# Will this change to a Trainium2 kernel pass its check?

The kernel runs 3 model parts in a row (gpt2xl, stablelm, starcoder3) on the 8 cores of one Trainium2 chip. It is written with Tile and Bass and kept as a source tree under src/, which a build step joins into one file. The check builds it, runs it in the instruction-level simulator with the race detector on, and compares the outputs with a reference. The source before the change passes.

## The change

~~~diff
--- a/src/gpt2xl/norm2.py
+++ b/src/gpt2xl/norm2.py
@@ -17,10 +17,8 @@
     ps = flip.transposes(m, s, m.xhat2, [(128 * k, c.krows(k)) for k in range(c.KT)], banks, 9, *ready)
     ps = [(t.rearrange("p (h t) -> p h t", h=2), mark, bank) for t, mark, bank in ps]
     flip.scaled(m, s, ps, lambda k: m.h2own[0:c.krows(k), :, k, :], gains, biases, pad)
-    return ready
-def with_bias(m, s, ready):
+def with_bias(m, s):
     m.pool.settle()
-    m.pool.wait(*ready)
     mark = m.pool.tick(m.nc.gpsimd.tensor_tensor(m.xres, m.xres, m.rowd, ALU.add))
     s.last(m.pool, m.xres, m.rowd)
     return mark
--- a/src/schedule.py
+++ b/src/schedule.py
@@ -45,10 +45,10 @@
         mixT = project.turned(m, s, m.bank[0:2])
         pads.repeated(m, s)
         mark = project.multiply(m, s, mixT, m.bank[2:6])
-        ready = norm2.run(m, s, mark, m.bank[6:8] + m.bank[0:2])
-        norm2.with_bias(m, s, ready)
+        norm2.run(m, s, mark, m.bank[6:8] + m.bank[0:2])
     exchanges.gather_h2(m, x)
     with section(m, "keys") as s:
+        norm2.with_bias(m, s)
         keys3.turn(m, s, m.bank[2:6])
 def gpt2xl_up(m):
     def loads_of_the_next(mark):
@@ -120,32 +120,32 @@
     return ready
 def starcoder3(m, x):
     ready = stablelm_down(m, x)
+    down2.scatter(m, x, 1)
     with section(m, "project3") as s:
         h3 = enter3.turn(m, s, ready, m.bank[0])
         warm.keep(m, s, m.bank[7], 6)
         project3.run(m, s, h3, m.bank[1])
         output3.residual(m, s)
-        warm.keep(m, s, m.bank[7], 16)
     project3.scatter(m, x)
-    down2.scatter(m, x, 1)
+    with section(m, "finish2") as s:
+        for n in range(4):
+            down2.finish(m, s, n, m.bank[2 + n])
+        warm.keep(m, s, m.bank[7], 6)
+    down2.send(m, x)
+    down2.store(m)
     with section(m, "attend3") as s:
         past, new = m.bank[1:3], m.bank[3]
         turned = rotary3.key(m, s)
         views, marks = scores3.past_scores(m, s, rotary3.query(m, s, m.bank[0]), past)
         new_mark = scores3.new_scores(m, s, rotary3.key_columns(m, s, m.bank[4], turned), new)
-        down2.finish(m, s, 0, m.bank[5])
-        down2.finish(m, s, 1, m.bank[6])
+        warm.keep(m, s, m.bank[7], 2)
         mark = scores3.minus_max(m, s, views, marks, new_mark, new, past, m.bank[0])
         warm.keep(m, s, m.bank[7], 2)
         marks = scores3.exponentials(m, s, views, mark, new, past)
-        down2.finish(m, s, 2, m.bank[6])
-        down2.finish(m, s, 3, m.bank[7])
+        warm.keep(m, s, m.bank[7], 4)
         values3.run(m, s, marks, m.bank[4], m.bank[5])
+        warm.keep(m, s, m.bank[7], 12)
     values3.gather(m, x)
-    down2.send(m, x)
-    with section(m, "wait3") as s:
-        warm.keep(m, s, m.bank[7], 16)
-    down2.store(m)
     with section(m, "output3") as s:
         output3.run(m, s, m.bank[6])
     output3.send(m, x)
~~~

## Review

This look reads the first 80 lines of src/schedule.py to learn where each section opens and closes, and which calls stand around the moved norm2 calls.

~~~text
$ cat -n src/schedule.py | sed -n '1,80p'
1	from concourse import mybir
2	from src.common import consts, exchange, warm
3	from src.common.lines import section
4	from src.common.stream import tiled
5	from src.gpt2xl import attention, down, exchanges, finish, front, loads, norm2, pads, project, up, vectors
6	from src.gpt2xl import config as c1
7	from src.stablelm import config as c2
8	from src.stablelm import down as down2
9	from src.stablelm import enter as enter2
10	from src.stablelm import hidden as hidden2
11	from src.starcoder3 import constants as constants3
12	from src.starcoder3 import enter as enter3
13	from src.starcoder3 import keys as keys3
14	from src.starcoder3 import output as output3
15	from src.starcoder3 import project as project3
16	from src.starcoder3 import rotary as rotary3
17	from src.starcoder3 import scores as scores3
18	from src.starcoder3 import values as values3
19	def weights(m, s, names, *after):
20	    for dst, name in names:
21	        m.stream.load(s, dst, tiled(dst, m.ins[name]), *after)
22	def prologue(m):
23	    front.start(m)
24	    vectors.first(m)
25	    consts.make(m)
26	    scratch = m.mixT.rearrange("p k t -> p (k t)")
27	    consts.pick(m, scratch[:, 0:128].rearrange("p (r a) -> p r a", r=8))
28	    constants3.pick8(m, scratch[0:64, 128:192].rearrange("p (r a) -> p r a", r=8))
29	    constants3.make(m)
30	    pads.first(m)
31	def gpt2xl_attention(m, x):
32	    state = ({}, {}, {})
33	    attention.run_a(m, state)
34	    exchanges.scatter_mix(m, x, 0)
35	    with section(m, "own") as s:
36	        constants3.signed_sine(m, s)
37	        pads.later(m, s)
38	        project.residual(m, s)
39	    attention.run_b(m, state)
40	    exchanges.scatter_mix(m, x, 1)
41	    with section(m, "b_down") as s:
42	        loads.bias_down(m, s)
43	def gpt2xl_middle(m, x):
44	    with section(m, "project") as s:
45	        mixT = project.turned(m, s, m.bank[0:2])
46	        pads.repeated(m, s)
47	        mark = project.multiply(m, s, mixT, m.bank[2:6])
48	        ready = norm2.run(m, s, mark, m.bank[6:8] + m.bank[0:2])
49	        norm2.with_bias(m, s, ready)
50	    exchanges.gather_h2(m, x)
51	    with section(m, "keys") as s:
52	        keys3.turn(m, s, m.bank[2:6])
53	def gpt2xl_up(m):
54	    def loads_of_the_next(mark):
55	        weights(m, s, [(m.wd2, "stablelm_w_down")], mark)
56	        keys3.load(m, s, m.V3, "v_past")
57	        hidden2.weights(m, s)
58	    with section(m, "up0") as s:
59	        up.run(m, s, 0, m.bank[0:4], loads_of_the_next)
60	    with section(m, "up1") as s:
61	        up.run(m, s, 1, m.bank[0:4])
62	def block(m, x, b, banks, before=None):
63	    with section(m, f"down{b}") as s:
64	        if before:
65	            before(s)
66	        down.run(m, s, b, banks)
67	    exchanges.scatter_part(m, x, b)
68	def gpt2xl_down(m, x):
69	    low, high = m.bank[0:4], m.bank[4:8]
70	    for b in range(3):
71	        block(m, x, b, (high, low)[b % 2])
72	    centred = {}
73	    def sums(s):
74	        mark = finish.run(m, s, (0, 1), low, c2.STATS, enter2.statistics(m, s))
75	        centred[0] = enter2.centre(m, s, mark)
76	    block(m, x, 3, low, sums)
77	    with section(m, "turn2") as s:
78	        enter2.turn(m, s, centred[0], m.bank[0])
79	    enter2.gather(m, x)
80	    enter3.gather_residual(m, x)
~~~

The lines showed section "project" at 44 to 49 and "keys" at 51 and 52, with exchanges.gather_h2 between them. This look reads lines 80 to 159 of src/schedule.py: what follows the moved down2 calls?

~~~text
$ cat -n src/schedule.py | sed -n '80,159p'
80	    enter3.gather_residual(m, x)
81	    exchanges.send_y0(m, x, 0)
82	    block(m, x, 4, high)
83	    exchanges.store_y0(m, 0)
84	    block(m, x, 5, low)
85	def stablelm_up(m, x):
86	    with section(m, "hidden_a") as s:
87	        for f in range(3):
88	            hidden2.run(m, s, f, m.bank[4 + 2 * (f % 2):6 + 2 * (f % 2)])
89	    with section(m, "finish_b") as s:
90	        finish.run(m, s, (2, 3, 4, 5), m.bank[0:4], c1.CHUNKS)
91	    exchanges.send_y0(m, x, 1)
92	    with section(m, "hidden_b") as s:
93	        names = ((m.w3[:, :, 0:384], "w_q"), (m.w3[:, :, 384:416], "w_k"), (m.w3[:, :, 416:448], "w_v"))
94	        weights(m, s, [(t, "starcoder3_" + name) for t, name in names])
95	        wide = lambda name: m.ins["starcoder3_" + name][None, :].partition_broadcast(24)
96	        m.stream.load(s, m.b3w, [(m.b3w[:, a:a + n], wide(name)) for a, name, n in ((0, "b_q", 384), (384, "b_k", 32), (416, "b_v", 32))])
97	        m.stream.load(s, m.bo3w, [(m.bo3w, wide("b_o"))])
98	        for f in range(3, c2.FT):
99	            hidden2.run(m, s, f, m.bank[4 + 2 * (f % 2):6 + 2 * (f % 2)])
100	        down2.pad(m, s)
101	def stablelm_down(m, x):
102	    for n in range(4):
103	        with section(m, f"down2_{n}") as s:
104	            if not n:
105	                weights(m, s, [(m.wo3, "starcoder3_w_o")])
106	            down2.chunk(m, s, 0, n, m.bank[n])
107	        if n % 2:
108	            enter3.gather_parts(m, x, n // 2)
109	    down2.scatter(m, x, 0)
110	    with section(m, "rows3") as s:
111	        m.act.tick(m.nc.scalar.activation(m.warm, m.minus_half, mybir.ActivationFunctionType.Exp))
112	        s.last(m.act, m.warm, m.minus_half)
113	        for n in range(4):
114	            down2.chunk(m, s, 1, n, m.bank[4 + n])
115	        mark = enter3.rows(m, s, m.bank[0:4])
116	        m.sp.wait(mark)
117	        ready = enter3.centre(m, s, mark)
118	        warm.keep(m, s, m.bank[7], 10)
119	    exchanges.store_y0(m, 1)
120	    return ready
121	def starcoder3(m, x):
122	    ready = stablelm_down(m, x)
123	    with section(m, "project3") as s:
124	        h3 = enter3.turn(m, s, ready, m.bank[0])
125	        warm.keep(m, s, m.bank[7], 6)
126	        project3.run(m, s, h3, m.bank[1])
127	        output3.residual(m, s)
128	        warm.keep(m, s, m.bank[7], 16)
129	    project3.scatter(m, x)
130	    down2.scatter(m, x, 1)
131	    with section(m, "attend3") as s:
132	        past, new = m.bank[1:3], m.bank[3]
133	        turned = rotary3.key(m, s)
134	        views, marks = scores3.past_scores(m, s, rotary3.query(m, s, m.bank[0]), past)
135	        new_mark = scores3.new_scores(m, s, rotary3.key_columns(m, s, m.bank[4], turned), new)
136	        down2.finish(m, s, 0, m.bank[5])
137	        down2.finish(m, s, 1, m.bank[6])
138	        mark = scores3.minus_max(m, s, views, marks, new_mark, new, past, m.bank[0])
139	        warm.keep(m, s, m.bank[7], 2)
140	        marks = scores3.exponentials(m, s, views, mark, new, past)
141	        down2.finish(m, s, 2, m.bank[6])
142	        down2.finish(m, s, 3, m.bank[7])
143	        values3.run(m, s, marks, m.bank[4], m.bank[5])
144	    values3.gather(m, x)
145	    down2.send(m, x)
146	    with section(m, "wait3") as s:
147	        warm.keep(m, s, m.bank[7], 16)
148	    down2.store(m)
149	    with section(m, "output3") as s:
150	        output3.run(m, s, m.bank[6])
151	    output3.send(m, x)
152	def phase(m, sems, outs, *stages):
153	    with exchange.opened(m, outs, sems) as cc:
154	        x = exchange.Phase(m, cc)
155	        for stage in stages:
156	            stage(m, x)
157	        assert x.used == sems
158	def run(m):
159	    prologue(m)
~~~

The first lines showed that norm2.with_bias takes ready from norm2.run inside section "project". This look reads src/gpt2xl/norm2.py: which tiles does with_bias read and write, and what does the dropped wait on ready order?

~~~text
$ cat -n src/gpt2xl/norm2.py | sed -n '1,60p'
1	from concourse import mybir
2	from src.common import flip, norm
3	from src.gpt2xl import config as c
4	from src.gpt2xl.norm1 import columns
5	ALU = mybir.AluOpType
6	CUT = 900
7	def run(m, s, stats_mark, banks):
8	    st, mv = m.st[0][0:c.ROWS, :, :], m.mv[0][0:c.ROWS, :]
9	    mark = norm.aggregate(m, s, st, mv, 4, stats_mark)
10	    root, mark = norm.scales(m, s, mv, c.EPS, mark)
11	    ready = [norm.centred(m, s, line, m.xhat2[:, a:b], m.xres[:, a:b], mv, one)
12	             for line, a, b, one in ((m.dve, 0, CUT, root), (m.act, CUT, c.D, mark))]
13	    m.pool.wait(mark)
14	    pad = m.pool.tick(m.nc.gpsimd.memset(m.h2own[64:128, :, 12, :], 0.0))
15	    s.last(m.pool, m.h2own)
16	    gains, biases = columns(m, 30, 43)
17	    ps = flip.transposes(m, s, m.xhat2, [(128 * k, c.krows(k)) for k in range(c.KT)], banks, 9, *ready)
18	    ps = [(t.rearrange("p (h t) -> p h t", h=2), mark, bank) for t, mark, bank in ps]
19	    flip.scaled(m, s, ps, lambda k: m.h2own[0:c.krows(k), :, k, :], gains, biases, pad)
20	    return ready
21	def with_bias(m, s, ready):
22	    m.pool.settle()
23	    m.pool.wait(*ready)
24	    mark = m.pool.tick(m.nc.gpsimd.tensor_tensor(m.xres, m.xres, m.rowd, ALU.add))
25	    s.last(m.pool, m.xres, m.rowd)
26	    return mark
~~~

The first lines showed that down2 is imported from src.stablelm in src/schedule.py line 8. This look reads src/stablelm/down.py: what do scatter, finish, send and store read, write, wait on and increment?

~~~text
$ cat -n src/stablelm/down.py | sed -n '1,80p'
1	from concourse import mybir
2	from src.common import flip, gemm
3	from src.common.consts import rows_of
4	from src.stablelm import config as c
5	ALU = mybir.AluOpType
6	OWN = slice(64, 96)
7	def chunk(m, s, j, n, bank):
8	    a, rows = 512 * n, 64 if j else 128
9	    ps = bank.f32[0:rows, :]
10	    pairs = [(m.hid2[0:c.frows(f), f, 128 * j:128 * j + rows], m.wd2[0:c.frows(f), f, a:a + 512]) for f in range(c.FT)]
11	    out = m.part2[2][0:rows, a:a + 512] if j else m.part2[n // 2][:, a % 1024:a % 1024 + 512]
12	    flip.copied(m, s, (m.dve, m.act)[n % 2], out, ps, gemm.chain(m, s, ps, bank, pairs), bank)
13	def pad(m, s):
14	    m.pool.settle()
15	    m.pool.tick(m.nc.gpsimd.memset(m.part2[2][64:128, :], 0.0))
16	    s.last(m.pool, m.part2[2])
17	def scatter(m, x, j):
18	    for n in range(2) if not j else (2,):
19	        out = m.recv2[0][:, 1024 * n:1024 * n + 1024] if not j else m.recv2[1]
20	        x.scatter(out, m.part2[n], "R (S a) n -> S (R a) n")
21	def finish(m, s, n, bank):
22	    nc, a, y, one = m.nc, 512 * n, m.y0[OWN, :], m.ident[OWN, OWN]
23	    ps, cut = bank.f32[OWN, :], min(512, c.DIN - 512 * n)
24	    m.pe.wait(*bank.freed)
25	    for j in range(2):
26	        nc.tensor.matmul(ps, rows_of(m, 16 * j, 32), m.recv2[j][:, a:a + 512], start=not j, stop=False)
27	    if cut < 512:
28	        nc.tensor.matmul(ps[:, cut:512], one, y[:, 0:512 - cut], start=False, stop=False)
29	    m.act.wait(m.pe.tick(nc.tensor.matmul(ps[:, 0:cut], one, y[:, a:a + cut], start=False, stop=True)))
30	    bank.freed = (m.act.tick(nc.scalar.copy(m.y1[OWN, a:a + 512], ps)),)
31	    s.last(m.pe, bank.f32, m.pick, m.ident, m.y0, *m.recv2)
32	    s.last(m.act, bank.f32, m.y1)
33	def send(m, x):
34	    x.gather(m.y1all, m.y1[OWN, :], "R (j a) n -> S (j R a) n", j=2)
35	def store(m):
36	    m.nc.sync.dma_start(m.outs[1], m.y1all[0:192, :], cond=m.pid == 0, max_dma_last_dim=2048)
~~~

The change drops the wait of gpsimd on norm.centred, which reads m.xres at norm2.py lines 11 and 12, and moves the add to section "keys". This look reads src/common/lines.py: what do section, last, settle and tick order between sections?

~~~text
$ cat -n src/common/lines.py | sed -n '1,80p'
1	from contextlib import contextmanager
2	class Line:
3	    def __init__(self, m, name, engine, step=1):
4	        self.name, self.e, self.sem, self.step = name, engine, m.tc.alloc_semaphore("line_" + name), step
5	        self.n, self.seen, self.part = 0, {}, None
6	    def tick(self, inst):
7	        inst.then_inc(self.sem, self.step)
8	        self.n += self.step
9	        return self, self.n, self.part
10	    def wait(self, *marks):
11	        for mark in marks:
12	            if mark is None or mark[2] != self.part or self.seen.get(mark[0].name, 0) >= mark[1]:
13	                continue
14	            self.seen[mark[0].name] = mark[1]
15	            self.e.wait_ge(mark[0].sem, mark[1])
16	    def mark(self):
17	        return self, self.n, self.part
18	    def settle(self):
19	        self.wait(self.mark())
20	class Section:
21	    def __init__(self, m, serial):
22	        self.m, self.ends, self.serial = m, {}, serial
23	    def last(self, line, *tensors):
24	        for t in tensors:
25	            name = t.tensor.name
26	            self.ends.setdefault(name, [self.m.arena.whole[name], {}])[1][line.name] = (line, line.n)
27	    def fill(self, done):
28	        for t, by in self.ends.values():
29	            for line, n in by.values():
30	                done.setdefault((line.sem, n), []).append(t)
31	        for line in self.m.lines:
32	            if line.n:
33	                done.setdefault((line.sem, line.n), [])
34	@contextmanager
35	def section(m, name):
36	    done, s = {}, Section(m, m.sections)
37	    m.sections += 1
38	    for line in m.lines:
39	        line.n, line.seen, line.part = 0, {}, s.serial
40	    with m.tc.tile_critical(name=name, done=done):
41	        yield s
42	        s.fill(done)
43	def make(m):
44	    nc = m.nc
45	    m.sections = 0
46	    m.pe, m.act, m.dve, m.pool, m.sp = (
47	        Line(m, n, e) for n, e in (("pe", nc.tensor), ("act", nc.scalar), ("dve", nc.vector), ("pool", nc.gpsimd), ("sp", nc.sync)))
48	    m.lines = [m.pe, m.act, m.dve, m.pool, m.sp]
~~~

The lines of src/stablelm/down.py showed that scatter and send go through an exchange object and finish through bank.freed. This look reads src/common/exchange.py: which semaphore and order does each exchange use, and how are they counted in Phase?

~~~text
$ cat -n src/common/exchange.py | sed -n '1,80p'
1	from concourse import mybir
2	from concourse.replica_groups import get_cc_xor_peer_info
3	CHIP = [list(range(8))]
4	class Phase:
5	    def __init__(self, m, cc):
6	        self.m, self.cc, self.used = m, cc, 0
7	    def slot(self):
8	        self.used += 1
9	        return self.cc.sems[self.used - 1]
10	    def gather(self, out, src, pattern, **sizes):
11	        sem = self.slot()
12	        inc = self.cc.remote_dma_broadcast_einops(out, src, remote_sem=sem, repeat=pattern, sizes=sizes)
13	        self.cc.wait_inc(sem, inc, acquire=[out])
14	    def scatter(self, out, src, pattern, **sizes):
15	        sem = self.slot()
16	        inc = self.cc.remote_dma_broadcast_einops(out, src, remote_sem=sem, rearrange=pattern, sizes=sizes)
17	        self.cc.wait_inc(sem, inc, acquire=[out])
18	    def to_rank0(self, out, src):
19	        cc, sem, m = self.cc, self.slot(), self.m
20	        peers = [get_cc_xor_peer_info(rank, rank) for rank in range(1, 8)]
21	        for arm in m.tc.SwitchCoreId([mybir.EngineType.Pool]):
22	            rank = arm.logical % 8
23	            if rank:
24	                peer = get_cc_xor_peer_info(arm.logical, rank, node_id_4=arm.node_id_4)
25	                cc.remote_dma(out[rank], src, remote_sem=sem, pid=peer.peer_pid, routing_id=peer.peer_routing_id,
26	                              dma_engine_mask=peer.peer_dma_mask)
27	            else:
28	                cc.wait_entry_barrier(synchronizes=[out])
29	                cc.wait_inc(sem, sum(p.peer_dma_mask.bit_count() for p in peers), acquire=[out])
30	        m.nc.sync.dma_start(out[0], src)
31	def opened(m, outs, sems):
32	    return m.tc.collective(replica_groups=CHIP, sems=sems, shared_outs=outs)
~~~

The lines of src/stablelm/down.py showed m.y1, m.y1all, m.recv2 and m.y0 in finish, send and store. This look searches src/ for y1all, recv2, y1, part2, recvp3, b3w and xres: where are they allocated, and where else are they read or written?

~~~text
$ grep -rnE 'y1all|recv2|\by1\b|part2|recvp3|\.b3w|xres' src
src/starcoder3/project.py:8:    m.dve.wait(m.dve.tick(m.nc.vector.tensor_tensor(m.q3, low, m.b3w, ALU.add)))
src/starcoder3/project.py:11:    s.last(m.dve, m.q3, m.b3w, bank.f32)
src/starcoder3/plan.py:43:    m.b3w = p("b3w", "F", 17792, [24, 448])
src/starcoder3/enter.py:7:    x.gather(m.p16[n], m.part2[n][1:33:2, :], "R p n -> S (R p) n")
src/starcoder3/enter.py:8:    x.gather(m.p8[n], m.part2[n][33:49:2, :], "R p n -> S (R p) n")
src/schedule.py:96:        m.stream.load(s, m.b3w, [(m.b3w[:, a:a + n], wide(name)) for a, name, n in ((0, "b_q", 384), (384, "b_k", 32), (416, "b_v", 32))])
src/schedule.py:170:    phase(m, 13, [*m.p16, *m.p8, *m.recv2, m.q72, m.kn, m.vn, m.mixall, m.y1all, m.y2], starcoder3)
src/common/tables.py:17:    m.y1all = m.nc.dram_tensor("y1all", [256, 2048], BF16)[:, :]
src/gpt2xl/norm2.py:11:    ready = [norm.centred(m, s, line, m.xhat2[:, a:b], m.xres[:, a:b], mv, one)
src/gpt2xl/norm2.py:24:    mark = m.pool.tick(m.nc.gpsimd.tensor_tensor(m.xres, m.xres, m.rowd, ALU.add))
src/gpt2xl/norm2.py:25:    s.last(m.pool, m.xres, m.rowd)
src/gpt2xl/project.py:7:    m.pool.tick(m.nc.gpsimd.tensor_tensor(m.xres, m.xown, m.rowb, ALU.add))
src/gpt2xl/project.py:8:    s.last(m.pool, m.xres, m.xown, m.rowb)
src/gpt2xl/project.py:29:        mark = m.dve.tick(nc.vector.tensor_tensor(m.xres[:, a:a + size], ps, m.xres[:, a:a + size], ALU.add))
src/gpt2xl/project.py:33:        mark = m.dve.tick(nc.vector.bn_stats(m.st[0][0:c.ROWS, n, :], m.xres[:, a:a + size]))
src/gpt2xl/project.py:34:    s.last(m.dve, m.xres, m.st[0])
src/gpt2xl/plan.py:24:    m.xres = p("xres", "H", 0, [96, c.D], F32)
src/gpt2xl/finish.py:13:        mark = m.dve.tick(m.nc.vector.tensor_tensor(m.y0[lo:lo + n, a:a + size], ps, m.xres[lo:lo + n, a:a + size], ALU.add))
src/gpt2xl/finish.py:15:        s.last(m.dve, bank.f32, m.xres, m.y0)
src/stablelm/down.py:11:    out = m.part2[2][0:rows, a:a + 512] if j else m.part2[n // 2][:, a % 1024:a % 1024 + 512]
src/stablelm/down.py:15:    m.pool.tick(m.nc.gpsimd.memset(m.part2[2][64:128, :], 0.0))
src/stablelm/down.py:16:    s.last(m.pool, m.part2[2])
src/stablelm/down.py:19:        out = m.recv2[0][:, 1024 * n:1024 * n + 1024] if not j else m.recv2[1]
src/stablelm/down.py:20:        x.scatter(out, m.part2[n], "R (S a) n -> S (R a) n")
src/stablelm/down.py:26:        nc.tensor.matmul(ps, rows_of(m, 16 * j, 32), m.recv2[j][:, a:a + 512], start=not j, stop=False)
src/stablelm/down.py:30:    bank.freed = (m.act.tick(nc.scalar.copy(m.y1[OWN, a:a + 512], ps)),)
src/stablelm/down.py:31:    s.last(m.pe, bank.f32, m.pick, m.ident, m.y0, *m.recv2)
src/stablelm/down.py:32:    s.last(m.act, bank.f32, m.y1)
src/stablelm/down.py:34:    x.gather(m.y1all, m.y1[OWN, :], "R (j a) n -> S (j R a) n", j=2)
src/stablelm/down.py:36:    m.nc.sync.dma_start(m.outs[1], m.y1all[0:192, :], cond=m.pid == 0, max_dma_last_dim=2048)
src/stablelm/plan.py:13:    m.part2 = [p(f"part2{n}", "B", 8448 + 2048 * n, [128, 1024]) for n in range(2)] + [p("part22", "B", 12544, [128, c.D])]
src/stablelm/plan.py:16:    m.recv2 = [p(f"recv2{j}", "F", 9600 + 4096 * j, [128, c.D]) for j in range(2)]
src/stablelm/plan.py:17:    m.y1 = p("y1own", "G", 4096, [96, c.D])
~~~

The search for tensors showed the plan lines of xres, part2, recv2, y1 and b3w with pool letters and offsets, b3w at src/starcoder3/plan.py line 43. This look reads that file from line 36 on: what are the sizes and offsets of the tiles there?

~~~text
$ cat -n src/starcoder3/plan.py | sed -n '36,60p'
36	    m.neg72 = p("neg72", "B", 7648, [72, 1], F32)
37	    m.bo3w = p("bo3w", "B", 7680, [24, 384])
38	    m.P3 = p("P3", "G", 0, [128, c.NJ, c.NS])
39	    m.pnew = p("pnew", "G", 1600, [3, 72])
40	    m.mixT3 = p("mixT3", "G", 1792, [128, 72])
41	    m.rs = p("rs", "G", 1984, [128, 72], F32)
42	    m.mixall = p("mixall", "G", 2304, [128, 8, 72])
43	    m.b3w = p("b3w", "F", 17792, [24, 448])
44	    m.gained3 = p("gained3", "D", 4096, [128, c.KT, 24], F32)
45	    m.mv3 = p("mv3", "K", 2272, [24, 4], F32)
46	    m.cosb = p("cosb", "K", 3040, [72, 64])
47	    m.sinb = p("sinb", "K", 3168, [72, 64])
48	    m.ss = p("ss", "K", 3296, [72, 2, 64], F32)
49	    m.st3 = p("st3", "K", 1952, [24, 6, 6], F32)
50	    m.pick8 = p("pick8", "K", 3808, [64, 24])
51	    m.mask3 = p("mask3", "K", 3872, [3, 2, 3, 12])
~~~

The first look showed keys3.turn as the other part of section "keys", src/schedule.py line 52. This look reads src/starcoder3/keys.py: which tiles does it read and write, and on which engines?

~~~text
$ cat -n src/starcoder3/keys.py | sed -n '1,60p'
1	from src.common import flip
2	from src.starcoder3 import config as c
3	def load(m, s, dst, name, *after):
4	    src = m.ins["starcoder3_" + name].rearrange("t g (p j) e -> p g t (j e)", j=c.NJ)
5	    parts = [(dst[:, 3 * g:3 * g + 3, :, :].rearrange("p t j e -> p t (j e)"), src[:, g, :, :]) for g in range(2)]
6	    return m.stream.load(s, dst, parts, *after)
7	def turn(m, s, banks):
8	    flat, out = (t.rearrange("p a j e -> p (a j) e") for t in (m.Kn, m.KT3))
9	    for n in range(9):
10	        bank, w = banks[n % len(banks)], min(8, 66 - 8 * n)
11	        m.pe.wait(*bank.freed)
12	        for i in range(w):
13	            inst = m.nc.tensor.transpose(bank.bf16[:, 128 * i:128 * i + 128], flat[:, 8 * n + i, :], m.ident)
14	        mark = m.pe.tick(inst)
15	        s.last(m.pe, bank.f32, m.Kn, m.ident)
16	        dst = out[:, 8 * n:8 * n + w, :].rearrange("p a e -> p (a e)")
17	        flip.copied(m, s, (m.dve, m.act)[n % 2], dst, bank.bf16[:, 0:128 * w], mark, bank)
~~~

The lines of src/gpt2xl/norm2.py showed xres handed to norm.centred on vector and scalar engines. This look reads src/common/norm.py: does norm.centred list xres under both engines through s.last?

~~~text
$ cat -n src/common/norm.py | sed -n '1,60p'
1	from concourse import mybir
2	ALU = mybir.AluOpType
3	ACT = mybir.ActivationFunctionType
4	def stats(m, s, src, chunks, st, mv, ready, again=0):
5	    nc, n = m.nc, len(chunks)
6	    m.dve.wait(*ready)
7	    for i, (a, size) in enumerate(chunks):
8	        mark = m.dve.tick(nc.vector.bn_stats(st[:, i, :], src[:, a:a + size]))
9	    return aggregate(m, s, st, mv, n, mark, again)
10	def aggregate(m, s, st, mv, n, mark, again=0):
11	    nc = m.nc
12	    m.dve.wait(mark)
13	    if again:
14	        m.dve.wait(m.dve.tick(nc.vector.tensor_copy(st[:, n:n + again, :], st[:, 0:again, :])))
15	    mark = m.dve.tick(nc.vector.bn_aggr(mv[:, 0:2], st[:, 0:n + again, :]))
16	    s.last(m.dve, st, mv)
17	    return mark
18	def scales(m, s, mv, eps, mark, bias=True):
19	    g, lo, n = m.nc.gpsimd, mv.start_partition(), mv.shape[0]
20	    m.dve.wait(mark)
21	    m.pool.wait(m.dve.tick(m.nc.vector.tensor_scalar(mv[:, 1:2], mv[:, 1:2], eps, None, ALU.add)))
22	    root = m.pool.tick(g.tensor_tensor(mv[:, 2:3], mv[:, 1:2], m.minus_half[lo:lo + n, :], ALU.pow))
23	    s.last(m.dve, mv)
24	    if bias:
25	        m.pool.wait(root)
26	        mark = m.pool.tick(g.tensor_scalar(mv[:, 3:4], mv[:, 0:1], mv[:, 2:3], -1.0, ALU.mult, ALU.mult))
27	    s.last(m.pool, mv, m.minus_half)
28	    return root, mark
29	def centred(m, s, line, out, src, mv, *ready):
30	    line.wait(*ready)
31	    if line is m.act:
32	        inst = m.nc.scalar.activation(out, src, ACT.Identity, bias=mv[:, 3:4], scale=mv[:, 2:3])
33	    else:
34	        inst = m.nc.vector.tensor_scalar(out, src, mv[:, 0:1], mv[:, 2:3], ALU.subtract, ALU.mult)
35	    mark = line.tick(inst)
36	    s.last(line, out, src, mv)
37	    return mark
~~~

The lines of src/schedule.py showed scores3.past_scores, new_scores, minus_max and exponentials around the moved finish calls. This look reads src/starcoder3/scores.py: which banks, marks and engines do they use, and what did finish add to their order?

~~~text
$ cat -n src/starcoder3/scores.py | sed -n '1,80p'
1	from concourse import mybir
2	from src.starcoder3 import config as c
3	ACT = mybir.ActivationFunctionType
4	ALU = mybir.AluOpType
5	AX = mybir.AxisListType
6	SPLIT = (7, 4)
7	def past_scores(m, s, ready, past):
8	    marks, views = [], []
9	    m.pe.wait(ready)
10	    for i, n in enumerate(SPLIT):
11	        view = past[i].f32[:, 0:72 * n].rearrange("p (j n) -> p j n", n=72)
12	        m.pe.wait(*past[i].freed)
13	        for j in range(n):
14	            for a in range(c.PAIRS):
15	                inst = m.nc.tensor.matmul(view[:, j, 12 * a:12 * a + 12], m.KT3[:, a, 7 * i + j, :], m.qT3[:, 12 * a:12 * a + 12],
16	                                          start=j == 0 and a == 0, stop=False, skip_group_check=True)
17	        marks.append(m.pe.tick(inst))
18	        views.append(view)
19	    s.last(m.pe, m.KT3, m.qT3, *(b.f32 for b in past))
20	    return views, marks
21	def new_scores(m, s, ready, new):
22	    nc = m.nc
23	    m.pe.wait(ready, *new.freed)
24	    for g in range(2):
25	        nc.tensor.matmul(new.f32[0:3, 36 * g:36 * g + 36], m.kT3[:, g, :], m.qT3[:, 36 * g:36 * g + 36], start=not g, stop=False,
26	                         skip_group_check=True)
27	    mark = m.pe.tick(nc.tensor.matmul(new.f32[0:3, 0:72], m.ident[0:3, 0:3], m.mask3.rearrange("p g t h -> p (g t h)"),
28	                                      start=False, stop=False, skip_group_check=True))
29	    s.last(m.pe, m.qT3, m.kT3, m.ident, m.mask3, new.f32)
30	    return mark
31	def minus_max(m, s, views, marks, new_mark, new, past, turn):
32	    nc, v = m.nc, m.nc.vector
33	    m.act.wait(new_mark)
34	    snb = m.act.tick(nc.scalar.copy(m.snb, new.f32[0:3, 0:72]))
35	    s.last(m.act, m.snb, new.f32)
36	    for i in range(2):
37	        m.dve.wait(marks[i])
38	        mark = m.dve.tick(v.tensor_reduce(m.mx3[i], views[i].rearrange("p j n -> p n j"), AX.X, ALU.max))
39	    m.dve.wait(mark)
40	    mark = m.dve.tick(v.tensor_tensor(m.mx3[2], m.mx3[0], m.mx3[1], ALU.max))
41	    m.pe.wait(snb, mark, *turn.freed)
42	    nc.tensor.transpose(turn.bf16[0:72, 0:128], m.mx3[2], m.ident)
43	    m.dve.wait(m.pe.tick(nc.tensor.transpose(turn.bf16[0:72, 128:131], m.snb, m.ident[0:3, 0:3])))
44	    mark = m.dve.tick(v.tensor_reduce(m.neg72, turn.bf16[0:72, 0:131], AX.X, ALU.max, negate=True))
45	    turn.freed = (mark,)
46	    m.dve.wait(mark)
47	    mark = m.dve.tick(v.tensor_scalar(m.diag, m.ident[0:72, 0:72], m.neg72, None, ALU.mult))
48	    s.last(m.pe, m.mx3[2], m.snb, m.ident, turn.f32)
49	    s.last(m.dve, m.neg72, m.diag, m.ident, turn.f32, *m.mx3, *(b.f32 for b in past))
50	    return mark
51	def exponentials(m, s, views, mark, new, past):
52	    nc, out = m.nc, []
53	    m.pe.wait(mark)
54	    for i, n in enumerate(SPLIT):
55	        m.act.wait(m.pe.tick(nc.tensor.matmul(views[i], m.ones[0:72, :], m.diag.unsqueeze(1).to_broadcast([72, n, 72]),
56	                                              start=False, stop=True, skip_group_check=True)))
57	        out.append(m.act.tick(nc.scalar.activation(m.P3[:, 7 * i:7 * i + n, :], views[i], ACT.Exp, scale=c.SCALE)))
58	        past[i].freed = (out[-1],)
59	    ps = new.f32[0:3, 0:72]
60	    m.act.wait(m.pe.tick(nc.tensor.matmul(ps, m.ones[0:72, 0:3], m.diag, start=False, stop=True, skip_group_check=True)))
61	    out.append(m.act.tick(nc.scalar.activation(m.pnew, ps, ACT.Exp, scale=c.SCALE)))
62	    new.freed = (out[-1],)
63	    s.last(m.pe, m.ones, m.diag, new.f32, *(b.f32 for b in past))
64	    s.last(m.act, m.P3, m.pnew, new.f32, *(b.f32 for b in past))
65	    return out
~~~

The lines of src/schedule.py showed values3.run on banks 4 and 5 after the finish calls, and the change puts values3.gather after warm.keep. This look reads src/starcoder3/values.py: which waits and banks does it use?

~~~text
$ cat -n src/starcoder3/values.py | sed -n '1,60p'
1	from concourse import mybir
2	from src.common import gemm
3	from src.starcoder3 import config as c
4	ALU = mybir.AluOpType
5	def run(m, s, marks, total, mix):
6	    nc = m.nc
7	    out = mix.f32
8	    m.pe.wait(*marks, *mix.freed)
9	    pairs = [(m.ones, m.P3[:, j, :]) for j in range(c.NJ)] + [(m.ones[0:3, :], m.pnew)]
10	    m.dve.wait(gemm.chain(m, s, total.f32[:, 0:72], total, pairs))
11	    rs = m.dve.tick(nc.vector.reciprocal(m.rs, total.f32[:, 0:72]))
12	    total.freed = (rs,)
13	    s.last(m.dve, total.f32)
14	    for a in range(c.PAIRS):
15	        cols = slice(12 * a, 12 * a + 12)
16	        for j in range(c.NJ):
17	            nc.tensor.matmul(out[:, cols], m.V3[:, a, j, :], m.P3[:, j, cols], start=j == 0, stop=False)
18	        g = 128 * (a // 3)
19	        inst = nc.tensor.matmul(out[:, cols], m.vnb[:, g:g + 128], m.pnew[:, cols], start=False, stop=True)
20	    m.dve.wait(m.pe.tick(inst), rs)
21	    mark = m.dve.tick(nc.vector.tensor_tensor(m.mixT3, out[:, 0:72], m.rs, ALU.mult))
22	    mix.freed = (mark,)
23	    s.last(m.pe, m.V3, m.vnb, mix.f32)
24	    s.last(m.dve, m.mixT3, m.rs, mix.f32)
25	def gather(m, x):
26	    x.gather(m.mixall, m.mixT3, "R p n -> S p R n")
~~~

How wait_inc and sends are ordered on gpsimd stays open. Does the changed kernel pass the check?

## Verdict

1. The change moves with_bias into section "keys" without its wait, and moves down2.scatter(1) ahead of project3, and finish, send and store ahead of attend3.
2. xres: the old wait covered the vector and scalar reads. Now norm.py line 36 lists xres under both lines, lines.py 23 to 30 pass those counts to Tile, and the later section waits for them. keys.py touches neither xres nor rowd. Closed.
3. y1own holds G 4096 to 8192 (2048 columns of 2 bytes); P3, pnew, mixT3, rs and mixall start at 2304 or below. recv2[1] ends at F 17792, where b3w starts. Closed.
4. Lost order from finish: scores.py 33, 37, 41, 53 and values.py 8 wait for their own marks. Bank 5 of values3 and banks 2 to 5 of finish2 are ordered by section listings. Closed.
5. Semaphores: exchange.py gives each exchange its own slot, in the same order on each core; the total stays 13.
6. The heaviest risk is a gpsimd cycle: scatter(1) needs rows3, send needs finish2, and finish2 needs recv2; none needs attend3, so likely no cycle. Tile's order of wait_inc, and flip.py and pads.py, were not read and stay open.

Forecast: passes.

## The check

~~~text
tile_stack_gpt2xl_stablelm_starcoder3.py: 43 modules, 1493 lines
Relative error of output 0 in the simulator: 3.959e-03
Relative error of output 1 in the simulator: 5.572e-03
Relative error of output 2 in the simulator: 6.179e-03
1 passed
~~~

## What the pass rests on

The check printed one pass with relative errors up to 6.179e-03; those lines do not show why, and wait_inc order, flip.py and pads.py remain unread. In the old schedule send stood behind values3.gather; now it directly follows section finish2. Does the run fail when m.y1 is listed as finished after the first of the four copies in src/stablelm/down.py line 32?

The listing of m.y1 under the scalar engine's line in down2.finish makes down2.send wait until all four copies of section finish2 have written m.y1. Formerly send also stood behind values3.gather, whose mixT3 depended on the exponentials; on the scalar engine these stood after finish calls 0 and 1 but before calls 2 and 3, so they were no guard for the last two copies. With m.y1 listed for n = 0 alone, its finished value is 1, the count after the first copy, so the remote DMA may read columns 512 to 2047 while copies 1 to 3 still write them.

~~~diff
--- a/src/stablelm/down.py
+++ b/src/stablelm/down.py
@@ -29,7 +29,7 @@
     m.act.wait(m.pe.tick(nc.tensor.matmul(ps[:, 0:cut], one, y[:, a:a + cut], start=False, stop=True)))
     bank.freed = (m.act.tick(nc.scalar.copy(m.y1[OWN, a:a + 512], ps)),)
     s.last(m.pe, bank.f32, m.pick, m.ident, m.y0, *m.recv2)
-    s.last(m.act, bank.f32, m.y1)
+    s.last(m.act, bank.f32, *(() if n else (m.y1,)))
 def send(m, x):
     x.gather(m.y1all, m.y1[OWN, :], "R (j a) n -> S (j R a) n", j=2)
 def store(m):
~~~

The build likely accepts the kernel, and the run likely stops with a RaceCondition between the send's read of y1own and a scalar-engine copy; a bad read of y1own is the second possibility.

~~~text
tile_stack_gpt2xl_stablelm_starcoder3.py: 43 modules, 1493 lines
E   concourse.bass_interp.WorkerFailure: Worker process crashed during simulation: 7 (exit code 1), 8 (exit code 1)
E   Worker 7 raised RuntimeError: Attempt to read data for sbuf tensor timed_kernel/y1own_189 (id: 102) accessed memory that's potentially conflicting with
E     - timed_kernel/hid0_147 (debug: Some(OpDebugInfo(OpDebugInfoData { op_name: None, tensorizer_id: None, filename: Some("tile_stack_gpt2xl_stablelm_starcoder3.py"), lineno: Some(37), bass_funcname: Some("common_arena__Arena.place"), kernel_name: Some("test_tile_stack_gpt2xl_stablelm_starcoder3:timed_kernel"), 
E     - timed_kernel/hid1_148 (debug: Some(OpDebugInfo(OpDebugInfoData { op_name: None, tensorizer_id: None, filename: Some("tile_stack_gpt2xl_stablelm_starcoder3.py"), lineno: Some(37), bass_funcname: Some("common_arena__Arena.place"), kernel_name: Some("test_tile_stack_gpt2xl_stablelm_starcoder3:timed_kernel"), 
E    [len(self.mem_ids) = 157]
E   caused by RuntimeError: in instruction I-4159: OpDebugInfo(OpDebugInfoData { op_name: None, tensorizer_id: None, filename: Some("tile_stack_gpt2xl_stablelm_starcoder3.py"), lineno: Some(166), bass_funcname: Some("common_exchange__Phase.gather"), kernel_name: Some("test_tile_stack_gpt2xl_stablelm_starcoder3:timed_kernel"), 
E   (The other workers' errors are in this exception's `raised`, and on stderr.)
1 failed
~~~

## Why

In src/stablelm/down.py each finish call copies 512 columns into m.y1 on the scalar engine and lists m.y1 at that engine's count. Section.last in src/common/lines.py overwrites the earlier count, so section finish2 lists m.y1 at the fourth copy; down2.send, which reads m.y1, now directly follows that section. This kernel passed. With m.y1 listed for n = 0 alone, the run failed in Phase.gather: a read of y1own met bytes potentially conflicting with hid0 and hid1; the printed lines show no RaceCondition. The runs do not isolate the moved with_bias or the moved down2.scatter. To carry away: m.y1 listed at the last of its four copies went with a pass before and after the change; listed at the first, in the changed schedule, it went with a bad read in the gather.

Read before the verdict: src/schedule.py:1-80, src/schedule.py:80-159, src/gpt2xl/norm2.py:1-60, src/stablelm/down.py:1-80, src/common/lines.py:1-80, src/common/exchange.py:1-80, src/starcoder3/plan.py:36-60, src/starcoder3/keys.py:1-60, src/common/norm.py:1-60, src/starcoder3/scores.py:1-80, src/starcoder3/values.py:1-60.
